# Will this change to a Trainium2 kernel pass its check?

The kernel runs 4 model parts in a row (falcon, t5enc, olmo, t5dec) on the 8 cores of one Trainium2 chip. It is written with Tile and Bass and kept as a source tree under src/, which a build step joins into one file. The check builds it, runs it in the instruction-level simulator with the race detector on, and compares the outputs with a reference. The source before the change passes.

## The change

~~~diff
--- a/src/olmo/layer.py
+++ b/src/olmo/layer.py
@@ -25,14 +25,16 @@
     def __init__(self, program, ins, out):
         super().__init__(program, ins, out, PLAN)
         self.sc, self.pr, self.pn, self.pts, self.x2ps, self.yn = {}, {}, {}, {}, {}, {}
-        self.gu, self.fs, self.gu_fresh, self.ys = {}, {}, set(), []
+        self.w, self.gu, self.fs, self.gu_fresh, self.ys = {}, {}, {}, set(), []
     def load_tables(self):
         with self.nc.allow_non_contiguous_dma(reason="rows of 128 bytes"):
             self.stream(table_loads(self), together=True, name="olmo_tables")
     def early(self):
         def attention(behind):
-            self.stream(qkv_loads(self), behind=behind, name="olmo_qkv")
-        return attention, lambda _: make_matrices(self), lambda _: self.stream(o_loads(self), name="olmo_o")
+            self.stream(qkv_loads(self, ("w_q", "w_k")), behind=behind, name="olmo_qk")
+        def values(_):
+            self.stream([*qkv_loads(self, ("w_v",)), *o_loads(self)], name="olmo_vo")
+        return attention, lambda _: make_matrices(self), values
     @contextmanager
     def exchange(self, also, slots):
         landing_tiles(self)
--- a/src/olmo/plan.py
+++ b/src/olmo/plan.py
@@ -6,17 +6,17 @@
 from src.olmo.config import F, FT, H, NT, T, YW
 TABLES = ("ca_q", "sa_q", "ca_k", "sa_k")
 PLACES = {
-    "w_q0": 20, "w_q1": 24, "w_k0": 28, "w_k1": 188, "w_v0": 192, "w_v1": 196,
+    "w_q0": 20, "w_q1": 24, "w_k0": 28, "w_k1": 188, "w_v0": 58, "w_v1": 62,
     "prob0": 20, "prob1": 21, "qh0": 23, "kh0": 23.5, "qh1": 24, "kh1": 24.5,
     "x2T": 20, **{f"hT{m}": 28 + m / 2 for m in range(FT)}, "yn0": 188, "yn1": 192,
     **{f"part{i}_{n}": 188 + 4 * i + n for i in range(NT) for n in range(4)},
     "mix_all0": 32, "mix_all1": 36, "y_all0": 40, "y_all1": 44.125, "y_own0": 48.25, "y_own1": 48.78125, "ssq_all": 49.5,
     **{f"{name}{i}": 66 + 4 * i + n for n, name in enumerate(TABLES) for i in range(NT)},
     "wd0": 58, "wd1": 66, "wd2": 148, "wd3": 196,
-    "sel4": 90.78125,
+    "sel4": 202,
     "ang": 163.0625, "gq": 203.5, "gk": 204, "ga": 95, "gm": 95.5,
     "wo0": 91, "wo1": 81.75, "late": 96,
-    **{f"w{name}{n}": at + 4 * j for n, at in enumerate((50, 58, 132, 140, 96, 104)) for j, name in enumerate("gu")},
+    **{f"w{name}{n}": at + 4 * j for n, at in enumerate((50, 124, 132, 140, 96, 104)) for j, name in enumerate("gu")},
     "wg6": 116, "wu6": 156,
 }
 SHELVES = ((0, 20), (74, 76))
@@ -25,7 +25,7 @@
 SLOTS = 7
 LATE_SLOTS = 2
 IN_FLIGHT = 4
-GATE_UP_EARLY = 4
+GATE_UP_EARLY = 2
 def name_slots(ex):
     for name in ("ssq", "mix0", "mix1", "y1"):
         ex.slot(name)
@@ -50,9 +50,9 @@
     blocks = bass.AP(ins["g_m2"], 0, [[0, P // N_CORES], [CW, N_CORES], [1, CW]])
     angles = [Load(ang, by_tile(ins[m][:, :]), ang[:, j, :, :]) for j, m in enumerate(("cos", "sin"))]
     return [*gains, Load(s.tile("gm", [P, CW]), blocks), *angles]
-def qkv_loads(s):
-    s.w, loads = {}, []
-    for m in ("w_q", "w_k", "w_v"):
+def qkv_loads(s, names):
+    loads = []
+    for m in names:
         src, s.w[m] = s.ins[m].rearrange("(r p i) n -> p r i n", p=P, i=2), {}
         for h in range(2):
             t = s.tile(f"{m}{h}", [P, 4, 2, CW])
--- a/src/t5enc/config.py
+++ b/src/t5enc/config.py
@@ -33,6 +33,6 @@
 FEED_FORWARD = """
     F0.1 X2 F0.2 F0.3 X3 O4 O5 X4 F0.4 X5 I0 Z0 G1 Z1 G2 Z2 L1 G3 Z3 D0 D1 W0 W1 L0 G4
 """
-LATE = "Z4 G5 Z5 D2 L2"
+LATE = "Z4 B0 B1 G5 Z5 D2 L2"
 LATE_ROWS = ((4, 0, 256), (5, 0, 128), (3, 0, 128), (5, 128, 256), (3, 128, 256))
 
--- a/src/t5enc/ffn.py
+++ b/src/t5enc/ffn.py
@@ -67,7 +67,7 @@
     accumulate(e, bank[:, lo:hi], hidden, first=False, each=covered_by_hid(e, i), skip_group_check=True)
     evacuate(e, "act", e.outp[i % N_OUT][:, lo:hi], bank[:, lo:hi])
 def send_out(e, i, lo, hi):
-    src = e.outp[i % N_OUT][:, lo:hi]
+    src = (e.outp[i % N_OUT] if i >= HANDED else e.handed[i])[:, lo:hi]
     e.ex.to_rank0(("rows", i), rows_view(e, i), [(slice(lo, hi), src)], own=True, settle="rows", last=hi == CW)
 def hand_out(e, i):
     halves, hidden, out = two_halves(e.next_bank()), slots(hid_view(e, i)), two_halves(e.outp[i])
@@ -76,18 +76,17 @@
         accumulate(e, halves[:, m, :], pairs, first=m == 0, last=m == 1, each=covered_by_hid(e, i), skip_group_check=True)
     plus(e, out, halves, e.xyraw[:, :, tokens(i)])
     e.spread("out", i, out_view(e, i), e.outp[i][:], settle=group_of(i))
-    rows, turned = e.outp[i + HANDED], blocks_of(e.next_bank(), 2)
+    rows, turned = e.handed[i], blocks_of(e.next_bank(), 2)
     transpose_blocks(e, turned, [out[:, m, :] for m in range(2)])
     evacuate(e, "act", rows[:].rearrange("t (q m) -> t m q", m=2), turned)
     rows_to_owners(e.ex, ("own", i), e.own_rows[:, i, :], rows[:], settle=group_of(i))
-    e.ex.to_rank0(("rows", i), rows_view(e, i), [(slice(0, CW), rows[:])], own=True, settle="rows")
 def store_out(e, i):
-    if i < HANDED:
-        e.arrive("out", i, [out_view(e, i)], hold=True)
     e.store(e.out[i * P : (i + 1) * P, :], flat(rows_view(e, i)))
-    if i == NT - 1:
-        return
-    seen = [rows_view(e, i)] + [out_view(e, i), hid_view(e, i)] * (i < HANDED)
+    if i < NT - 1:
+        let_sync_see(e, [rows_view(e, i)], one_by_one=True)
+def await_out(e, i):
+    e.arrive("out", i, [out_view(e, i)], hold=True)
+    seen = [out_view(e, i), hid_view(e, i)]
     if i == 0:
         seen += [mix_view(e, n) for n in range(NT)] + [t[:] for t in (*e.xy, *e.ssq)]
     let_sync_see(e, seen, one_by_one=True)
--- a/src/t5enc/layer.py
+++ b/src/t5enc/layer.py
@@ -11,7 +11,7 @@
 from src.t5enc.config import (
     ATTENTION, DH, FEED_FORWARD, HANDED, HAND_OVER, LATE, LATE_ROWS, NF, NT, START,
 )
-from src.t5enc.ffn import down, ffn_unit, ffn_up, hand_out, send_hid, send_out, store_out
+from src.t5enc.ffn import await_out, down, ffn_unit, ffn_up, hand_out, send_hid, send_out, store_out
 from src.t5enc.oproj import ffn_columns, ffn_row, ffn_stats, project_o, residual_t, send_xy
 from src.t5enc.plan import (
     O_BANK, PLAN, PT_BANKS, RINGS, SCRATCH, SLOTS, S_BANKS, ZONE, attention_tiles, bias_loads, down_loads,
@@ -65,7 +65,8 @@
         run(FEED_FORWARD, steps)
         return Handed([out_view(self, i) for i in range(HANDED)], own=self.own_rows)
     def late_landings(self):
-        return [*(hid_view(self, i) for i in LATE_HID), *(rows_view(self, i) for i in range(HANDED, NT))]
+        self.numbered("rows", HANDED, [P, 8, CW])
+        return [*(hid_view(self, i) for i in LATE_HID), *(rows_view(self, i) for i in range(NT))]
     def late(self, ex):
         self.ex = ex
         run(LATE, self._feed_forward_steps())
@@ -74,11 +75,15 @@
         with self.nc.named_scope("t5enc.late_rows"):
             down(self, i, lo, hi, self.bank(bank))
             send_out(self, i, lo, hi)
+        if n == 0:
+            for i in range(HANDED):
+                store_out(self, i)
         if n == len(LATE_ROWS) - 1:
             let_sync_see(self, [hid_view(self, i) for i in range(HANDED, NT)], one_by_one=True)
     def store_late_rows(self):
         for i in range(HANDED, NT):
             store_out(self, i)
+        self.ex.settle("rows")
     def _constants(self):
         nc = self.nc
         self.consts.make_late()
@@ -156,7 +161,7 @@
         def load(n):
             self.load_next[n](self.ex.arrived.get(("out", 1)))
         return {
-            "F": up, "G": unit, "Z": lambda i: send_hid(self, i), "D": dn, "W": lambda i: store_out(self, i), "L": load,
-            "I": load_down,
+            "F": up, "G": unit, "Z": lambda i: send_hid(self, i), "D": dn, "W": lambda i: await_out(self, i), "L": load,
+            "I": load_down, "B": lambda i: send_out(self, i, 0, CW),
         }
 
--- a/src/t5enc/plan.py
+++ b/src/t5enc/plan.py
@@ -19,6 +19,7 @@
     "xyp0": 89, "xyp1": 89.5, "xyp2": 90, "sq0": 90.5, "sq1": 91, "sq2": 91.5,
     "w_o": 188, "v": 196, "xres": 199.0625, "own_rows": 204.5,
     **{f"hid{n}": 76 + 1.25 * n for n in range(N_SEND)}, **{f"outp{n}": 79.75 + 0.5 * n for n in range(N_OUT)},
+    **{f"handed{n}": 86 + 0.5 * n for n in range(HANDED)}, **{f"rows{n}": 192 + 4 * n for n in range(HANDED)},
     **{f"gu{n}": 81.75 + 0.5 * n for n in range(N_GU)}, **{f"gl{n}": 83.25 + 0.25 * n for n in range(N_GU)},
     **{f"rb2_{n}": 84 + 0.5 * n for n in range(2)}, **{f"sst{n}": 85 + 0.5 * n for n in range(2)},
 }
@@ -32,8 +33,8 @@
 PT_O = PB_O + N_PB * T * 2
 SCRATCH = PT_O + N_PT * T * 2
 LATE_HID = (NT - 2, NT - 1)
-LATE_SLOTS = len(LATE_HID) + NT - HANDED + 3
-SLOTS = 3 * NT - len(LATE_HID) + len(SSQ_GROUPS) + 3 * HANDED + 3
+LATE_SLOTS = len(LATE_HID) + NT + 3
+SLOTS = 3 * NT - len(LATE_HID) + len(SSQ_GROUPS) + 2 * HANDED + 2
 def slots(landed):
     return flat(landed).rearrange("p (k t) -> p k t", t=P)
 def mix_view(e, i):
@@ -46,7 +47,7 @@
 def out_view(e, i):
     return view(e.scratch, OUT_O + 4096 * i, [8, CW])
 def rows_view(e, i):
-    return view(e.scratch, OUT_O + 4096 * (i if i >= HANDED else i + HANDED), [8, CW])
+    return view(e.scratch, OUT_O + 4096 * i, [8, CW]) if i >= HANDED else e.t[f"rows{i}"][:]
 def ssq_group(i):
     return next(n for n, group in enumerate(SSQ_GROUPS) if i in group)
 def ssq_view(e, i):
@@ -80,6 +81,7 @@
     e.gu, e.gl = e.numbered("gu", N_GU, [P, 2 * P]), e.numbered("gl", N_GU, [P, P])
     e.rb2 = e.numbered("rb2_", 2, [P, P], F32)
     e.hid, e.outp = e.numbered("hid", N_SEND, [P, NF * P]), e.numbered("outp", N_OUT, [P, CW])
+    e.handed = e.numbered("handed", HANDED, [P, CW])
     e.sst = e.numbered("sst", 2, [P, 8 * 32])
     e.tile("own_rows", [P, HANDED, CW])
 def gain_loads(e):
~~~

## Review

The diff moves w_v0, w_v1, sel4, wg1 and wu1 in PLACES of src/olmo/plan.py and cuts GATE_UP_EARLY from 4 to 2. From that hunk: which tiles lie at 50 to 66, 124 to 132 and 202 kilobytes in olmo, and how are they loaded?

~~~text
$ cat -n src/olmo/plan.py | sed -n '1,80p'
1	from concourse import bass
2	from src.common.arena import Plan, flat, view
3	from src.common.constants import mark, zero_one
4	from src.common.hw import ALU, CW, D, F32, KD, N_CORES, P
5	from src.common.stream import Load, by_tile, on_all, weight
6	from src.olmo.config import F, FT, H, NT, T, YW
7	TABLES = ("ca_q", "sa_q", "ca_k", "sa_k")
8	PLACES = {
9	    "w_q0": 20, "w_q1": 24, "w_k0": 28, "w_k1": 188, "w_v0": 192, "w_v1": 196,
10	    "prob0": 20, "prob1": 21, "qh0": 23, "kh0": 23.5, "qh1": 24, "kh1": 24.5,
11	    "x2T": 20, **{f"hT{m}": 28 + m / 2 for m in range(FT)}, "yn0": 188, "yn1": 192,
12	    **{f"part{i}_{n}": 188 + 4 * i + n for i in range(NT) for n in range(4)},
13	    "mix_all0": 32, "mix_all1": 36, "y_all0": 40, "y_all1": 44.125, "y_own0": 48.25, "y_own1": 48.78125, "ssq_all": 49.5,
14	    **{f"{name}{i}": 66 + 4 * i + n for n, name in enumerate(TABLES) for i in range(NT)},
15	    "wd0": 58, "wd1": 66, "wd2": 148, "wd3": 196,
16	    "sel4": 90.78125,
17	    "ang": 163.0625, "gq": 203.5, "gk": 204, "ga": 95, "gm": 95.5,
18	    "wo0": 91, "wo1": 81.75, "late": 96,
19	    **{f"w{name}{n}": at + 4 * j for n, at in enumerate((50, 58, 132, 140, 96, 104)) for j, name in enumerate("gu")},
20	    "wg6": 116, "wu6": 156,
21	}
22	SHELVES = ((0, 20), (74, 76))
23	PLAN = Plan(PLACES, SHELVES)
24	BEHIND = {"y0": "ssq", "part0": "mix0", "part1": "mix1", "x": "ssq"}
25	SLOTS = 7
26	LATE_SLOTS = 2
27	IN_FLIGHT = 4
28	GATE_UP_EARLY = 4
29	def name_slots(ex):
30	    for name in ("ssq", "mix0", "mix1", "y1"):
31	        ex.slot(name)
32	    for name, before in BEHIND.items():
33	        ex.share(name, before)
34	def landing_tiles(s):
35	    s.lands(s.tile("ssq_all", [4 * N_CORES, P], F32))
36	    s.mix_all = s.lands(*s.numbered("mix_all", NT, [P, N_CORES, H, P]))
37	    s.y_all = s.lands(*s.numbered("y_all", NT, [P, N_CORES, YW], F32))
38	    s.y_own = s.lands(*s.numbered("y_own", NT, [P, YW], F32))
39	    s.part_all0 = view(flat(s.y_all[0]), 0, [N_CORES, CW])
40	    s.part_all1 = [view(flat(s.y_all[1]), 1024 * n, [512]) for n in range(4)]
41	    s.x_next, s.rows1 = flat(s.mix_all[0]), flat(s.mix_all[1], keep=2)
42	def attention_tiles(s):
43	    s.make(dict(stat=[4], rsc=[4]), F32)
44	    s.make(dict(qT=[H, T], kT=[H, T]))
45	    s.v, s.sm = s.numbered("v", NT, [P, CW]), s.numbered("sm", NT, [P, 8], F32)
46	    s.qr, s.kr = s.numbered("qr", NT, [P, CW], F32), s.numbered("kr", NT, [P, CW], F32)
47	def table_loads(s):
48	    ins, ang = s.ins, s.tile("ang", [P, 2, NT, 64])
49	    gains = [on_all(s.tile(name, [P, CW]), ins[m][:]) for name, m in (("gq", "g_qn"), ("gk", "g_kn"), ("ga", "g_a2"))]
50	    blocks = bass.AP(ins["g_m2"], 0, [[0, P // N_CORES], [CW, N_CORES], [1, CW]])
51	    angles = [Load(ang, by_tile(ins[m][:, :]), ang[:, j, :, :]) for j, m in enumerate(("cos", "sin"))]
52	    return [*gains, Load(s.tile("gm", [P, CW]), blocks), *angles]
53	def qkv_loads(s):
54	    s.w, loads = {}, []
55	    for m in ("w_q", "w_k", "w_v"):
56	        src, s.w[m] = s.ins[m].rearrange("(r p i) n -> p r i n", p=P, i=2), {}
57	        for h in range(2):
58	            t = s.tile(f"{m}{h}", [P, 4, 2, CW])
59	            loads.append(Load(t, src[:, 4 * h : 4 * h + 4, :, :]))
60	            s.w[m] |= {8 * h + 2 * r + i: t[:, r, i, :] for r in range(4) for i in range(2)}
61	    return loads
62	def o_loads(s):
63	    return [weight(s, f"wo{n}", [P, KD // 2, CW], "w_o", by_tile, cut) for n, cut in enumerate((slice(0, 8), slice(8, 16)))]
64	def gate_up_loads(s):
65	    s.wgu, s.wgu_tile, loads = {}, {}, []
66	    views = [s.ins[m].rearrange("(r p i) n -> p r i n", p=P, i=2) for m in ("w_gate", "w_up")]
67	    cuts = (0, 1, 2, 3, 4, 5, 6, 8)
68	    for lo, hi in zip(cuts, cuts[1:]):
69	        for j in range(2):
70	            t = s.tile(f"w{'gu'[j]}{lo}", [P, hi - lo, 2, F])
71	            loads.append(Load(t, views[j][:, lo:hi, :, :]))
72	            for r in range(lo, hi):
73	                s.wgu[j, r], s.wgu_tile[j, r] = t[:, r - lo, :, :], t
74	    return loads
75	def down_loads(s):
76	    s.wd = s.numbered("wd", 4, [P, 2, D])
77	    src = by_tile(s.ins["w_down"][:, :])
78	    return [Load(s.wd[q], src[:, 2 * q : 2 * q + 2, :]) for q in range(4)]
79	def make_matrices(s):
80	    each = [dict(base=-4 * r, pattern=[[-1, 4]], step=1) for r in range(N_CORES)]
~~~

It showed wd3 at 196, gq at 203.5, wd0 at 58 and old sel4 at 90.78125, with w_v0 and w_v1 loaded by qkv_loads as [P, 4, 2, CW]. The diff adds rows0 and rows1 at 192 and 196 and handed0 and handed1 from 86 in src/t5enc/plan.py: which t5enc tiles lie there?

~~~text
$ cat -n src/t5enc/plan.py | sed -n '1,80p'
1	from concourse import bass
2	from src.common.arena import KB, Plan, flat, view
3	from src.common.hw import CW, D, F32, KD, P
4	from src.common.stream import Load, by_partition
5	from src.t5enc.config import DH, FC, HANDED, HEADS, NB, NF, NT, STRIP, T
6	N_SN, N_PB, N_PT = 2, 4, 8
7	N_XY = 3
8	N_GU = 3
9	N_SEND = 3
10	SSQ_GROUPS = ((0,), (1,), (2, 3), (4, 5))
11	N_OUT = 4
12	PLACES = {
13	    **{f"xy{i}": 32 + 4 * i for i in range(NT)},
14	    "w_k": 92, "w_q": 100, "w_v": 108, "w_d": 96, "ssq_in0": 92, "ssq_in1": 92.5, "ssq_in2": 93, "ssq_in3": 94,
15	    "zone": 116, "late_zone": 140.03125, "scratch": 164,
16	    "w_u": 0, "kt": 20, "qt": 23, "rb": 26, "xs": 29, "w_g": 56,
17	    **{f"bias{h}": 76 + 2.75 * h for h in range(HEADS)},
18	    "junk": 87, "mixq0": 87, "mixq1": 87.5, "mixt0": 88, "mixt1": 88.5,
19	    "xyp0": 89, "xyp1": 89.5, "xyp2": 90, "sq0": 90.5, "sq1": 91, "sq2": 91.5,
20	    "w_o": 188, "v": 196, "xres": 199.0625, "own_rows": 204.5,
21	    **{f"hid{n}": 76 + 1.25 * n for n in range(N_SEND)}, **{f"outp{n}": 79.75 + 0.5 * n for n in range(N_OUT)},
22	    **{f"gu{n}": 81.75 + 0.5 * n for n in range(N_GU)}, **{f"gl{n}": 83.25 + 0.25 * n for n in range(N_GU)},
23	    **{f"rb2_{n}": 84 + 0.5 * n for n in range(2)}, **{f"sst{n}": 85 + 0.5 * n for n in range(2)},
24	}
25	SHELVES = ((202.0625, 203.5),)
26	PLAN = Plan(PLACES, SHELVES)
27	RINGS = dict(start=(3, 4, 5, 6, 7, 0, 1, 2), attention=(3,), hand_over=(4, 5, 6, 7, 3), feed_forward=range(8))
28	PT_BANKS, O_BANK, S_BANKS = (0, 1), 2, (4, 6)
29	ZONE, LATE_ZONE, HID, XYRAW_O = 24 * KB + 32, 23 * KB, 10 * KB, 20 * KB
30	SN_O = OUT_O = 0
31	PB_O = SN_O + N_SN * T * 4
32	PT_O = PB_O + N_PB * T * 2
33	SCRATCH = PT_O + N_PT * T * 2
34	LATE_HID = (NT - 2, NT - 1)
35	LATE_SLOTS = len(LATE_HID) + NT - HANDED + 3
36	SLOTS = 3 * NT - len(LATE_HID) + len(SSQ_GROUPS) + 3 * HANDED + 3
37	def slots(landed):
38	    return flat(landed).rearrange("p (k t) -> p k t", t=P)
39	def mix_view(e, i):
40	    zone, at = (e.late_zone, HID * i) if i < 2 else (e.zone, 4 * KB * (i - 2))
41	    return view(zone, at, [8, 2 * P])
42	def xy_view(e, i):
43	    return e.xy[i][:].rearrange("p (r c) -> p r c", r=8)
44	def hid_view(e, i):
45	    return view(e.zone if i // 2 % 2 else e.late_zone, HID * (i % 2), [8, NF * P])
46	def out_view(e, i):
47	    return view(e.scratch, OUT_O + 4096 * i, [8, CW])
48	def rows_view(e, i):
49	    return view(e.scratch, OUT_O + 4096 * (i if i >= HANDED else i + HANDED), [8, CW])
50	def ssq_group(i):
51	    return next(n for n, group in enumerate(SSQ_GROUPS) if i in group)
52	def ssq_view(e, i):
53	    n = ssq_group(i)
54	    view = e.ssq[n][:].rearrange("p (r k c) -> p r k c", r=8, c=32)
55	    return view[:, :, SSQ_GROUPS[n].index(i), :]
56	def first_tiles(e):
57	    e.w_qkv = e.tiles(("w_q", "w_k", "w_v"), [P, KD, CW])
58	    e.tile("g_a", [P, KD])
59	    e.tile("g_m", [P, 2])
60	def attention_tiles(e):
61	    e.make(dict(zone=[ZONE // 2], late_zone=[LATE_ZONE // 2], scratch=[SCRATCH // 2]))
62	    e.xt, e.xyraw = view(e.zone, 0, [KD, T]), view(e.late_zone, XYRAW_O, [2, T])
63	    e.bias = e.numbered("bias", HEADS, [P, STRIP])
64	    e.make(dict(
65	        junk=[D], xs=[NT, CW], qt=[2, T], kt=[2, T], v=[NT, HEADS, DH + 1], xres=[2, T], w_o=[KD, CW], w_g=[KD, FC],
66	        w_u=[KD, FC], flip=[P], split=[2 * NT], split2=[2 * NT],
67	    ))
68	    e.make(dict(
69	        rb=[T], g_af=[KD], ssx=[NT], rstd=[NT], ssq2=[8 * NT], rstd2=[NT], nmax=[2 * 2 * NT],
70	        rinv=[NT * HEADS],
71	    ), F32)
72	    e.ssqcol = e.numbered("ssqcol", 2, [P, 32])
73	    e.ssqrow = [e.tile(f"ssqrow{n}", [P, 32 * len(group)]) for n, group in enumerate(SSQ_GROUPS)]
74	def exchange_tiles(e):
75	    e.xy = e.numbered("xy", NT, [P, 16 * P])
76	    e.ssq = [e.tile(f"ssq_in{n}", [P, 8 * 32 * len(group)]) for n, group in enumerate(SSQ_GROUPS)]
77	    e.mixq, e.mixt = e.numbered("mixq", 2, [P, CW]), e.numbered("mixt", 2, [P, 2 * P])
78	    e.xyp, e.sq = e.numbered("xyp", N_XY, [P, 2 * P]), e.numbered("sq", N_XY, [P, 2 * P])
79	    e.tile("w_d", [P, 8 * NF, CW])
80	    e.gu, e.gl = e.numbered("gu", N_GU, [P, 2 * P]), e.numbered("gl", N_GU, [P, P])
~~~

It showed v placed at 196, xres at 199.0625 and w_o at 188, under the new rows1 and rows0, w_g at 56, under the new w_v0, and sst1 at 85.5 and mixq0 at 87, on either side of the new handed tiles. From the hunk on FEED_FORWARD and LATE in src/t5enc/config.py, which src/t5enc/layer.py runs: in which order do the steps W, B, L, Z and D run?

~~~text
$ cat -n src/t5enc/layer.py | sed -n '20,99p'
20	from src.t5enc.qkv import project_qk, project_v, row_broadcast, row_stats, transpose_x
21	class Encoder(Layer):
22	    def __init__(self, program, ins, out):
23	        super().__init__(program, ins, out, PLAN)
24	        self.ffn_steps = Steps(self.tc, "ffn", GATED)
25	    def use_banks(self, phase, tiles=None):
26	        tiles = tiles or {n: self.bank(n) for n in range(8) if n in RINGS[phase]}
27	        self.next_bank = Ring(tiles[n] for n in RINGS[phase]).next
28	    def spread(self, kind, i, dst, src, settle=None):
29	        self.ex.broadcast((kind, i), dst, src, settle=settle, **COLUMNS)
30	    def arrive(self, kind, i, tiles, hold=False):
31	        return self.ex.arrive((kind, i), tiles, hold=hold)
32	    def load_first(self):
33	        first_tiles(self)
34	        with self.nc.allow_non_contiguous_dma(reason="256 gains, 2 per partition"):
35	            self.stream(gain_loads(self), together=True, name="t5enc_gains")
36	        self.stream(qkv_loads(self), name="t5enc_qkv")
37	    def start(self, x):
38	        self.x = x.tiles
39	        attention_tiles(self)
40	        self.use_banks("start")
41	        self._constants()
42	        exponents(self, self.junk[:, 0:1], self.consts.ident[:, 0:1])
43	        self.stream([*bias_loads(self), *up_loads(self)], name="t5enc_up")
44	        run(START, self._start_steps())
45	        exchange_tiles(self)
46	        self._late_constants()
47	    def exchange(self):
48	        self.lands(*(mix_view(self, i) for i in range(2)))
49	        self.lands(self.zone[:, ZONE // 2 - 16 :], self.scratch[:, SCRATCH // 2 - 16 :])
50	        self.lands(*self.xy, *self.ssq, self.own_rows)
51	        return self.block(SLOTS)
52	    def attention(self):
53	        self.pt_bank, self.o_bank = [self.bank(n) for n in PT_BANKS], self.bank(O_BANK)
54	        self.use_banks("attention")
55	        self.s = [self.bank(n, (P, 1024)) for n in S_BANKS]
56	        run(ATTENTION, self._attention_steps())
57	    def feed_forward(self, *load_next):
58	        self.load_next, self.hid_ex = load_next, {}
59	        banks = [self.bank(n) for n in range(8)]
60	        self.pt_bank, self.o_bank = [banks[n] for n in PT_BANKS], banks[O_BANK]
61	        steps = self._attention_steps() | self._feed_forward_steps()
62	        self.use_banks("hand_over", banks)
63	        run(HAND_OVER, steps)
64	        self.use_banks("feed_forward", banks)
65	        run(FEED_FORWARD, steps)
66	        return Handed([out_view(self, i) for i in range(HANDED)], own=self.own_rows)
67	    def late_landings(self):
68	        return [*(hid_view(self, i) for i in LATE_HID), *(rows_view(self, i) for i in range(HANDED, NT))]
69	    def late(self, ex):
70	        self.ex = ex
71	        run(LATE, self._feed_forward_steps())
72	    def late_rows(self, n, bank):
73	        i, lo, hi = LATE_ROWS[n]
74	        with self.nc.named_scope("t5enc.late_rows"):
75	            down(self, i, lo, hi, self.bank(bank))
76	            send_out(self, i, lo, hi)
77	        if n == len(LATE_ROWS) - 1:
78	            let_sync_see(self, [hid_view(self, i) for i in range(HANDED, NT)], one_by_one=True)
79	    def store_late_rows(self):
80	        for i in range(HANDED, NT):
81	            store_out(self, i)
82	    def _constants(self):
83	        nc = self.nc
84	        self.consts.make_late()
85	        for col in self.ssqcol:
86	            nc.vector.memset(col[:], 0.0)
87	        nc.vector.memset(self.v[:, :, :, DH : DH + 1], 1.0)
88	        nc.vector.tensor_copy(self.g_af[:], self.g_a[:])
89	    def _late_constants(self):
90	        nc = self.nc
91	        for i in range(NT):
92	            own_columns(self, "gpsimd", self.xs[:, i, :], self.x[i])
93	        for ssq in self.ssq:
94	            nc.gpsimd.memset(ssq[:], 0.0)
95	        zero_one(self, self.flip, base=1 - P, pattern=[[1, P]], step=1)
96	    def _start_steps(self):
97	        evacs = []
98	        return {
99	            "T": lambda i: transpose_x(self, i),
~~~

The first pages showed LATE_SLOTS and SLOTS as counts in src/t5enc/plan.py, which the diff changes. Where in src/ are to_rank0, settle and slot defined, and where is late_landings called?

~~~text
$ grep -rnE 'def (to_rank0|settle|slot|share|arrive|spread|rows_to_owners|lands|store)\b|late_landings|LATE_SLOTS|\bSLOTS\b|\.settle\(|store_late_rows|late_row\b|LateEx' src
src/schedule.py:5:from src.olmo.plan import LATE_SLOTS as LATE_SLOTS_OLMO
src/schedule.py:10:from src.t5enc.plan import LATE_SLOTS
src/schedule.py:38:    with olmo.exchange(t5enc.late_landings(), LATE_SLOTS):
src/schedule.py:48:            olmo.hidden(store_late=t5enc.store_late_rows, load_next=t5dec.load_first)
src/schedule.py:53:    with t5dec.exchange(olmo.late_landings(), LATE_SLOTS_OLMO):
src/common/handover.py:12:def rows_to_owners(ex, name, dst, src, settle=None):
src/common/routes.py:11:def share(index, width):
src/common/exchange.py:18:    def slot(self, name):
src/common/exchange.py:22:    def share(self, name, other):
src/common/exchange.py:93:    def arrive(self, name, tiles, *, rank=None, hold=False):
src/common/exchange.py:103:    def settle(self, name):
src/common/exchange.py:120:    def to_rank0(
src/common/exchange.py:146:            self.settle(name)
src/common/program.py:47:    def lands(self, *tiles):
src/common/program.py:69:    def store(self, dst, src):
src/common/planner.py:117:    def settle(self, name, group, sent, us, prio):
src/common/planner.py:119:        return self.op(name, {"pool": (0.1, lambda: self.ex.settle(group))}, [wait], prio, scope=name)
src/t5dec/layer.py:13:    PLAN, SLOTS, attention_tiles, cross_loads, down, first_loads, hidden_loads, landing_tiles, more_loads,
src/t5dec/layer.py:37:        return self.block(SLOTS + slots)
src/t5dec/layer.py:48:        self.ex.settle("shared")
src/t5dec/plan.py:20:SLOTS = 3 + 4 + 1 + 5 + 4 + 1 + 2
src/t5dec/ffn.py:66:    def store(lo, hi):
src/olmo/layer.py:18:    GATE_UP_EARLY, IN_FLIGHT, PLAN, SLOTS, attention_tiles, down_loads, gate_up_loads, landing_tiles,
src/olmo/layer.py:40:        with self.block(SLOTS + slots):
src/olmo/layer.py:167:        self.ex.settle("part")
src/olmo/layer.py:175:    def late_landings(self):
src/olmo/final.py:37:    def store(lo, hi):
src/olmo/plan.py:25:SLOTS = 7
src/olmo/plan.py:26:LATE_SLOTS = 2
src/falcon/output.py:24:    def store():
src/falcon/output.py:31:        k.settle("settle_y", "y", a, 6.0, 8.5)
src/falcon/layer.py:49:                after.append(self.settle(f"settle_h2_{s - 1}", "h2", self.h2_in[s - 1], 8.0, 8.5))
src/falcon/qkv.py:118:        k.x_read.append(k.settle(f"settle_{tag}", tag, share[tag], 22.0, 8.5))
src/t5enc/layer.py:17:    O_BANK, PLAN, PT_BANKS, RINGS, SCRATCH, SLOTS, S_BANKS, ZONE, attention_tiles, bias_loads, down_loads,
src/t5enc/layer.py:28:    def spread(self, kind, i, dst, src, settle=None):
src/t5enc/layer.py:30:    def arrive(self, kind, i, tiles, hold=False):
src/t5enc/layer.py:51:        return self.block(SLOTS)
src/t5enc/layer.py:67:    def late_landings(self):
src/t5enc/layer.py:79:    def store_late_rows(self):
src/t5enc/plan.py:35:LATE_SLOTS = len(LATE_HID) + NT - HANDED + 3
(42 lines in all)
~~~

It showed to_rank0, settle and arrive defined in src/common/exchange.py, lines 93 to 146, and late_landings used at src/schedule.py:38. The step order stands in the diff's hunk of src/t5enc/config.py; the last uses of v, xres and w_o were not shown, and stay open. How do slots and settle groups work in exchange.py?

~~~text
$ cat -n src/common/exchange.py | sed -n '1,80p'
1	from contextlib import contextmanager
2	from concourse import bass
3	from src.common.arena import flat
4	from src.common.hw import ENG, N_CORES, WHOLE_CHIP
5	from src.common.routes import arms, engines_to, mask_of
6	COLUMNS = dict(repeat="R p f -> S p R f")
7	ROWS = dict(repeat="R p f -> S (R p) f")
8	SPREAD = dict(repeat="R (i j) f -> S (R i) (j f)", sizes={"i": 16, "j": 8})
9	TO_OWNERS = dict(rearrange="R (S t) c -> S (t R) c")
10	class Group:
11	    def __init__(self, slot):
12	        self.slot, self.due, self.sources = slot, [0] * N_CORES, [[] for _ in range(N_CORES)]
13	class Exchange:
14	    def __init__(self, tc, cc, number):
15	        self.tc, self.nc, self.cc, self.number = tc, tc.nc, cc, number
16	        self._free, self._slots, self._groups, self._due = iter(cc.sems), {}, {}, {}
17	        self.arrived = {}
18	    def slot(self, name):
19	        if name not in self._slots:
20	            self._slots[name] = next(self._free)
21	        return self._slots[name]
22	    def share(self, name, other):
23	        self._slots[name] = self._slots[other]
24	    def _owe(self, name, counts):
25	        due = self._due.setdefault(name, [0] * N_CORES)
26	        for rank, count in counts:
27	            due[rank] += count
28	    def _group(self, name):
29	        if name not in self._groups:
30	            self._groups[name] = Group(self.slot(("settle", name)))
31	        return self._groups[name]
32	    def _key(self, name):
33	        return f"sent{self.number}" + ("" if name is None else f".{name}")
34	    def covered(self, inst, name=None):
35	        reason = "the arrivals cover this core's own block"
36	        self.tc.declare_no_dep(inst.ins, group=self._key(name), reason=reason)
37	        return inst
38	    def broadcast(self, name, dst, src, *, settle=None, **pattern):
39	        group = self._group(settle) if settle else None
40	        count = self.cc.remote_dma_broadcast_einops(
41	            dst, src, remote_sem=self.slot(name), local_sem=group and group.slot, **pattern
42	        )
43	        self._owe(name, [(rank, count) for rank in range(N_CORES)])
44	        for rank in range(N_CORES) if group else ():
45	            group.due[rank] += self.nc.gpsimd.remote_dma_broadcast_local_sem_inc
46	            group.sources[rank].append(src)
47	        for key in (self._key(None), self._key(name)):
48	            self.tc.add_to_no_dep_group(key, self.cc.last_trigger.ins)
49	    def gather(self, name, dst, src, *, settle=None, **pattern):
50	        self.broadcast(name, dst, src, settle=settle, **pattern)
51	        self.arrive(name, [dst])
52	    def _post(self, arm, name, moves, group):
53	        to = [[(*arm.to(rank, engines), dst) for rank, dst in dsts] for engines, _, dsts in moves]
54	        local = group and group.slot
55	        if len(moves) == 1 and len(to[0]) == 1:
56	            (engines, src, _), [[(pnc, rid, dst)]] = moves[0], to
57	            return self.cc.remote_dma(
58	                dst, src, remote_sem=self.slot(name), local_sem=local, pid=pnc, routing_id=rid,
59	                dma_engine_mask=mask_of(engines),
60	            )
61	        return self.cc.remote_dma_fused(
62	            [
63	                bass.RemoteDMATransfer(
64	                    dma_engine_mask=mask_of(engines), srcs=[src],
65	                    dsts=[bass.Dst(dst, rid=rid, pnc=pnc, write_sem=self.slot(name).sem) for pnc, rid, dst in dsts],
66	                )
67	                for (engines, src, _), dsts in zip(moves, to)
68	            ],
69	            local_sem=local,
70	        )
71	    def send(self, name, plan, *, settle=None, apart=False):
72	        group = self._group(settle) if settle else None
73	        plans = [plan(rank) for rank in range(N_CORES)]
74	        for rank, moves in enumerate(plans):
75	            used = [e for lane, _, _ in moves for e in lane]
76	            assert len(used) == len({*used}), (rank, used)
77	            for lane, src, dsts in moves:
78	                self._owe(name, [(to, len(lane)) for to, _ in dsts])
79	                if group:
80	                    group.due[rank] += len(lane)
~~~

It showed that each slot takes one semaphore from cc.sems and each settle group takes one more, with due counts kept per rank. The body of to_rank0 and settle lies further on. How do to_rank0's own and last arguments and settle order sources, and when is the group's semaphore waited on?

~~~text
$ cat -n src/common/exchange.py | sed -n '81,160p'
81	                    group.sources[rank].append(src)
82	        for arm in arms(self.tc):
83	            if plans[arm.rank]:
84	                sent = self._post(arm, name, plans[arm.rank], group)
85	                if apart:
86	                    self.tc.declare_no_dep(sent.ins, group=self._key(None), reason="it shares no bytes with them")
87	    def deliver(self, name, plan, tiles, **how):
88	        self.send(name, plan, **how)
89	        self.arrive(name, tiles)
90	    @property
91	    def last_send(self):
92	        return self.cc.last_trigger
93	    def arrive(self, name, tiles, *, rank=None, hold=False):
94	        due = self._due[name]
95	        if rank is None:
96	            assert len({*due}) == 1 and due[0], (name, due)
97	        count = due[rank or 0]
98	        marker = self.cc.wait_inc(self.slot(name), count, acquire=[t[:] for t in tiles], block_collective=hold)
99	        if rank is None:
100	            del self._due[name]
101	        self.arrived[name] = marker
102	        return marker
103	    def settle(self, name):
104	        group = self._groups[name]
105	        due, sources = group.due, group.sources
106	        group.due, group.sources = [0] * N_CORES, [[] for _ in range(N_CORES)]
107	        if len({*due}) == 1:
108	            every = []
109	            for ap in (ap for one in sources for ap in one):
110	                if not any(ap is one for one in every):
111	                    every.append(ap)
112	            if due[0]:
113	                self.cc.wait_inc(group.slot, due[0], acquire_for_writing=every, block_collective=True)
114	            return
115	        for arm in arms(self.tc):
116	            if due[arm.rank]:
117	                self.cc.wait_inc(
118	                    group.slot, due[arm.rank], acquire_for_writing=sources[arm.rank], block_collective=True
119	                )
120	    def to_rank0(
121	        self, name, tile, pieces, cuts=((0, N_CORES),), *, store=None, own=False, lanes=None, settle=None,
122	        engines=(ENG.Pool,), last=True,
123	    ):
124	        slot_of = {rank: (name, n) for n, (lo, hi) in enumerate(cuts) for rank in range(lo, hi)}
125	        lanes = lanes or [engines_to(rank, 0) for rank in range(N_CORES)]
126	        group = self._group(settle) if settle else None
127	        senders = range(0 if own else 1, N_CORES)
128	        for rank in senders:
129	            self._owe(slot_of[rank], [(0, len(pieces) * len(lanes[rank]))])
130	            for _, src in pieces if group else ():
131	                group.due[rank] += len(lanes[rank])
132	                group.sources[rank].append(src)
133	        for arm in arms(self.tc, engines):
134	            for cols, src in pieces if arm.rank in senders else ():
135	                move = (lanes[arm.rank], src, [(0, tile[:, arm.rank, cols])])
136	                self._post(arm, slot_of[arm.rank], [move], group)
137	            for n, (lo, hi) in enumerate(cuts) if arm.rank == 0 and last else ():
138	                if any(self._due.get((name, n), ())):
139	                    self.arrive((name, n), [tile[:, lo:hi, :]], rank=0)
140	                if store:
141	                    store(lo, hi)
142	        for n in range(len(cuts)) if last else ():
143	            self._due.pop((name, n), None)
144	    def close(self):
145	        for name in self._groups:
146	            self.settle(name)
147	        assert not self._due, f"never awaited: {self._due}"
148	        assert next(self._free, None) is None, "more slots than names"
149	@contextmanager
150	def opened(program, slots, landings):
151	    tc = program.tc
152	    program.blocks += 1
153	    with tc.collective(replica_groups=WHOLE_CHIP, sems=slots, shared_outs=[t[:] for t in landings]) as cc:
154	        ex = Exchange(tc, cc, program.blocks)
155	        yield ex
156	        ex.close()
157	def gather_slots(ex, name, dst, src, settle=None):
158	    ex.gather(name, flat(dst), flat(src), settle=settle, **SPREAD)
~~~

It showed that settle waits through cc.wait_inc with block_collective, that to_rank0 calls arrive for rank 0, without hold, when last is set, and that close at line 144 asserts that no slot is left over. From the hunk at the early method of src/olmo/layer.py: where do w_v and the gate loads run?

~~~text
$ cat -n src/olmo/layer.py | sed -n '24,103p'
24	class Olmo(Layer):
25	    def __init__(self, program, ins, out):
26	        super().__init__(program, ins, out, PLAN)
27	        self.sc, self.pr, self.pn, self.pts, self.x2ps, self.yn = {}, {}, {}, {}, {}, {}
28	        self.gu, self.fs, self.gu_fresh, self.ys = {}, {}, set(), []
29	    def load_tables(self):
30	        with self.nc.allow_non_contiguous_dma(reason="rows of 128 bytes"):
31	            self.stream(table_loads(self), together=True, name="olmo_tables")
32	    def early(self):
33	        def attention(behind):
34	            self.stream(qkv_loads(self), behind=behind, name="olmo_qkv")
35	        return attention, lambda _: make_matrices(self), lambda _: self.stream(o_loads(self), name="olmo_o")
36	    @contextmanager
37	    def exchange(self, also, slots):
38	        landing_tiles(self)
39	        self.lands(*also)
40	        with self.block(SLOTS + slots):
41	            name_slots(self.ex)
42	            yield
43	    def qkv(self, x):
44	        self.xT, self.xown = [t.rearrange("p (k t) -> p k t", t=P) for t in x.tiles], x.own
45	        attention_tiles(self)
46	        self.gate_up = gate_up_loads(self)
47	        self.stream(self.gate_up[:GATE_UP_EARLY], in_flight=IN_FLIGHT, name="olmo_gate_up")
48	        self.nc.scalar.preload_act_table_set("natural_log_exp_and_others")
49	        q0 = self.bank(0, [P, CW], F32, "q0")
50	        project(self, q0, "w_q", 0)
51	        negated_sines(self)
52	        v = self.vps = [self.bank(4 + i, [P, CW], F32, f"v{i}") for i in range(NT)]
53	        sum_squares(self, q0, 0, 0)
54	        for i in range(NT):
55	            rope_tables(self, i, "q", self.gq[:])
56	            rope_tables(self, i, "k", self.gk[:])
57	        rotate(self, q0, "q", 0, self.qr[0])
58	        project_rotate(self, 1, 0, 2)
59	        project_rotate(self, 0, 1, 1)
60	        project_rotate(self, 1, 1, 3)
61	        project(self, v[0], "w_v", 0, range(0, 4))
62	        send_statistics(self, 6)
63	        project(self, v[0], "w_v", 0, range(4, KD))
64	        evacuate(self, "act", self.v[0][:], v[0][:])
65	    def attention(self, fill):
66	        fill(0, 7)
67	        qk_scales(self, 6)
68	        for i in range(NT):
69	            scale_keys(self, i)
70	        for i in range(NT):
71	            scale_queries(self, i)
72	        open_scores(self, 0, (2, 3))
73	        project(self, self.vps[1], "w_v", 1, range(0, 5))
74	        heads_T(self, self.kh0, self.kT, 0, 0, "dve")
75	        heads_T(self, self.qh0, self.qT, 0, 1, "act")
76	        heads_T(self, self.kh1, self.kT, 1, 4, "dve")
77	        heads_T(self, self.qh1, self.qT, 1, 7, "act")
78	        scores(self, 0)
79	        open_scores(self, 1, (6, 0))
80	        scores(self, 1)
81	        row_max(self, 0, 0)
82	        row_max(self, 0, 1)
83	        exponents(self, 0, 0)
84	        exponents(self, 0, 1)
85	        row_max(self, 1, 0)
86	        project(self, self.vps[1], "w_v", 1, range(5, 11))
87	        self.keep_warm(1, 1)
88	        normalize(self, 0, 0)
89	        normalize(self, 0, 1)
90	        exponents(self, 1, 0)
91	        row_max(self, 1, 1)
92	        exponents(self, 1, 1)
93	        probs_T(self, 0, (4, 1))
94	        mix_heads(self, 0, (2, 3))
95	        project(self, self.vps[1], "w_v", 1, range(11, KD))
96	        evacuate(self, "act", self.v[1][:], self.vps[1][:])
97	        self.tile("x2T", [P, KD, T])
98	        self.keep_warm(1, 0)
99	        normalize(self, 1, 0)
100	        normalize(self, 1, 1)
101	        probs_T(self, 1, (4, 5))
102	        mix_heads(self, 1, (6, 7))
103	        make_late_matrices(self)
~~~

It showed w_v read by project from olmo's qkv at line 61 to attention at line 95. The diff puts sel4 at 202, over the end of xres: where are sel4 and the load steps used?

~~~text
$ grep -rnE 'sel4|e\.(flip|xres|rstd2|g_m|g_a|split2|w_o|v)\b|late_rows|store_late|down_loads\(s|F0\.|Z4|"yn|"part\{|part\{i|part\{n|olmo\.(late|hidden|ffn|attention|qkv|exchange|early)' src
src/schedule.py:37:            x = t5enc.feed_forward(*olmo.early())
src/schedule.py:38:    with olmo.exchange(t5enc.late_landings(), LATE_SLOTS):
src/schedule.py:41:        with stage("olmo.qkv"):
src/schedule.py:42:            olmo.qkv(x)
src/schedule.py:43:        with stage("olmo.attention"):
src/schedule.py:44:            olmo.attention(t5enc.late_rows)
src/schedule.py:46:            olmo.output_projection(t5enc.late_rows)
src/schedule.py:47:        with stage("olmo.hidden"):
src/schedule.py:48:            olmo.hidden(store_late=t5enc.store_late_rows, load_next=t5dec.load_first)
src/schedule.py:53:    with t5dec.exchange(olmo.late_landings(), LATE_SLOTS_OLMO):
src/schedule.py:54:        with stage("olmo.late_rows"):
src/schedule.py:55:            olmo.late_rows(t5dec.ex)
src/olmo/layer.py:7:from src.olmo.attention import (
src/olmo/layer.py:12:from src.olmo.ffn import down, down_late_last, finish_hidden, gate_up, gate_up_open
src/olmo/layer.py:21:from src.olmo.qkv import (
src/olmo/layer.py:113:        loads = [*self.gate_up[GATE_UP_EARLY:], *down_loads(self)]
src/olmo/layer.py:116:    def hidden(self, store_late, load_next):
src/olmo/layer.py:119:        store_late()
src/olmo/layer.py:138:        self.part = [self.tiles([f"part{i}_{n}" for n in range(4)], [P, 512]) for i in range(NT)]
src/olmo/layer.py:177:    def late_rows(self, ex):
src/olmo/plan.py:11:    "x2T": 20, **{f"hT{m}": 28 + m / 2 for m in range(FT)}, "yn0": 188, "yn1": 192,
src/olmo/plan.py:12:    **{f"part{i}_{n}": 188 + 4 * i + n for i in range(NT) for n in range(4)},
src/olmo/plan.py:16:    "sel4": 90.78125,
src/olmo/plan.py:75:def down_loads(s):
src/olmo/plan.py:81:    zero_one(s, s.tile("sel4", [4 * N_CORES, 4], F32), *each)
src/olmo/attention.py:10:    sums_over_ranks(s, ps[:], s.ssq_all[:], s.sel4[:])
src/olmo/oproj.py:33:    yn = s.yn[i] = s.tile(f"yn{i}", [P, N_CORES, CW])
src/falcon/mlp.py:49:    part = k.at("part", [P, width], BF, f"part{s}_{i}_{lo}", plus=((3 * s + i - 1) * DC + lo) * 2)
src/t5enc/config.py:31:    A8 M3 A9 N4 P10 Y3 P11 X1 M4 A10 A11 F0.0 N5 O2 O3 M5
src/t5enc/config.py:34:    F0.1 X2 F0.2 F0.3 X3 O4 O5 X4 F0.4 X5 I0 Z0 G1 Z1 G2 Z2 L1 G3 Z3 D0 D1 W0 W1 L0 G4
src/t5enc/config.py:36:LATE = "Z4 G5 Z5 D2 L2"
src/t5enc/layer.py:72:    def late_rows(self, n, bank):
src/t5enc/layer.py:74:        with self.nc.named_scope("t5enc.late_rows"):
src/t5enc/layer.py:79:    def store_late_rows(self):
src/t5enc/layer.py:155:            self.stream(down_loads(self), behind=self.first_hidden, name="t5enc_down")
src/t5enc/plan.py:87:    return [Load(e.g_a, e.ins["g_a"][:].rearrange("(p j) -> p j", p=P)), Load(e.g_m, columns)]
src/t5enc/plan.py:95:    loads = [Load(e.w_o, src, e.w_o[:].rearrange("p (r j) n -> p r j n", j=2))]
src/t5enc/attention.py:35:        mix_values(e, out, (pt[:, tokens(b)] for b in range(NT)), (e.v[:, b, h, :] for b in range(NT)))
src/t5enc/attention.py:43:    transpose_out(e, blocks_of(e.next_bank(), 2), out, blocks, ident=e.flip[:])
src/t5enc/qkv.py:13:    transpose_gained(e, banks, out, e.x[i], e.g_a, e.g_af, acts=4 if i < 2 else 2)
(47 lines in all)
~~~

It showed sel4 as [32, 4] float32 read at src/olmo/attention.py:10, the LATE order, and late_rows passed as fill at src/schedule.py:44 and 46; xres's readers were not shown. The gate loads that follow GATE_UP_EARLY start at src/olmo/layer.py:113: do they and the matmuls on them come before or after the last late row and the stores of rows?

~~~text
$ cat -n src/olmo/layer.py | sed -n '103,182p'
103	        make_late_matrices(self)
104	    def output_projection(self, fill):
105	        x_part(self, 0, (0, 1))
106	        fill(1, 6)
107	        fill(2, 7)
108	        o_project(self, 0, (4, 5))
109	        o_project(self, 1, (4, 5))
110	        x_part(self, 1, (6, 7))
111	        fill(3, 5)
112	        fill(4, 5)
113	        loads = [*self.gate_up[GATE_UP_EARLY:], *down_loads(self)]
114	        self.stream(loads, behind=self.ex.arrived["y0"], in_flight=IN_FLIGHT, name="olmo_down")
115	        keep_warm_in(self, self.x2ps[1, 0][:], 3)
116	    def hidden(self, store_late, load_next):
117	        y_norm(self, 0)
118	        y_parts(self, 0, (2, 3))
119	        store_late()
120	        early, late = range(0, 4), range(4, 8)
121	        gate_up_open(self, early)
122	        gate_up(self, early, range(0, 2), slice(0, P))
123	        y_norm(self, 1)
124	        y_parts(self, 1, (4, 5))
125	        gate_up(self, early, range(0, 2), slice(P, T))
126	        gate_up_open(self, late)
127	        gate_up(self, late, range(0, 2))
128	        gate_up(self, range(0, 8), range(2, 14))
129	        load_next()
130	        self.nc.scalar.preload_act_table_set("silu_and_others")
131	        finish_hidden(self, range(14, KD))
132	        for i in range(NT):
133	            self.ex.broadcast("yown", self.y_own[i][:], self.ys[i][:], settle="part", **TO_OWNERS)
134	        self.ex.arrive("yown", self.y_own, hold=True)
135	    def down_product(self, load_more):
136	        self.nc.scalar.preload_act_table_set("natural_log_exp_and_others")
137	        self.tile("late", [P, 4, CW], F32)
138	        self.part = [self.tiles([f"part{i}_{n}" for n in range(4)], [P, 512]) for i in range(NT)]
139	        down_late_last(self, 0, (0, 1, 2), (0, 1, 2))
140	        for n in range(4):
141	            if n == 3:
142	                down(self, 0, n, (n,))
143	            send_partials(self, 0, n, "part0")
144	        load_more(self.ex.last_send)
145	        self.ex.arrive("part0", [self.part_all0])
146	        down(self, 1, 0, (5,))
147	        send_partials(self, 1, 0, "part1")
148	        own_rows(self, 4)
149	        down(self, 1, 1, (6,))
150	        send_partials(self, 1, 1, "part1")
151	        down(self, 1, 2, (7, 2))
152	        send_partials(self, 1, 2, "part1")
153	        self.ex.arrive("part1", self.part_all1[:3])
154	        for part in range(2):
155	            down(self, 1, 3, (5, 3), part)
156	            send_partials(self, 1, 3, "part13", slice(part * CW, (part + 1) * CW))
157	        self.ex.arrive("part13", self.part_all1[3:])
158	    def final_rows(self, begin_next, load_more):
159	        begin_next(0)
160	        y0 = self.bank(2, [P, CW], F32, "y0")
161	        add_partials(self, y0)
162	        square_rows(self, y0[:], 0)
163	        rows0 = self.tile("rows0", [P, CW])
164	        norm_and_add(self, 0, 0, rows0[:])
165	        rows_to_all(self.ex, "x", self.x_next, rows0[:])
166	        load_more(self.ex.last_send)
167	        self.ex.settle("part")
168	        self.store(self.out[0:P, :], self.x_next)
169	        begin_next(1)
170	        fo = self.bank(3, [P, CW], F32, "fo")
171	        fold_partials(self, fo)
172	        square_rows(self, fo[:], 1)
173	        norm_and_add(self, 1, 4, self.rows1[:, 0, :])
174	        return Handed([self.x_next], arrival=self.ex.arrived["x"])
175	    def late_landings(self):
176	        return [self.rows1]
177	    def late_rows(self, ex):
178	        self.ex = ex
179	        rows_to_rank0(self)
~~~

It showed fill(3, 5) and fill(4, 5) at lines 111 and 112 ahead of the loads at line 114, the gate_up matmuls and y_norm after that, and store_late at line 119. From the grep, lands and store stand at src/common/program.py:47 and 69: what becomes of a landing, and does every core store its rows?

~~~text
$ cat -n src/common/program.py | sed -n '22,100p'
22	    ):
23	        program = Program(tc, sbuf, psum)
24	        yield program
25	        program.arena.close()
26	class Layer:
27	    def __init__(self, program, ins, out, plan):
28	        self.program, self.tc, self.nc = program, program.tc, program.nc
29	        self.ins, self.out, self.t, self.landings = ins, out, {}, []
30	        self.consts, self.ids, self.stream = program.consts, program.ids, program.stream
31	        self.room = Room(program.arena, plan)
32	    def __getattr__(self, name):
33	        try:
34	            return self.__dict__["t"][name]
35	        except KeyError:
36	            raise AttributeError(f"neither an attribute nor a tile: {name}") from None
37	    def tile(self, name, shape, dtype=BF, **where):
38	        self.t[name] = self.room.tile(name, shape, dtype, **where)
39	        return self.t[name]
40	    def tiles(self, names, shape, dtype=BF):
41	        return [self.tile(name, shape, dtype) for name in names]
42	    def numbered(self, name, n, shape, dtype=BF):
43	        return self.tiles([f"{name}{i}" for i in range(n)], shape, dtype)
44	    def make(self, shapes, dtype=BF):
45	        for name, shape in shapes.items():
46	            self.tile(name, [P, *shape], dtype)
47	    def lands(self, *tiles):
48	        self.landings += tiles
49	        return tiles[0] if len(tiles) == 1 else list(tiles)
50	    def bank(self, key, shape=(P, 512), dtype=F32, name=None):
51	        return self.room.bank(key, shape, dtype, name)
52	    covers = False
53	    ex = None
54	    def products(self, out, pairs, **how):
55	        return products.accumulate(self, out, pairs, each=self.ex.covered if self.covers and self.ex else None, **how)
56	    def project(self, out, w, x, columns=(0, 1), **how):
57	        for n, m in enumerate(columns):
58	            last = self.products(out[:, n, :], products.onto_columns(w, x, m), **how)
59	        return last
60	    def transpose(self, ps, out, blocks, split=(("dve", 0),)):
61	        products.transpose_out(self, ps, out, blocks, split)
62	    def keep_warm(self, n, bank):
63	        products.keep_warm(self, self.bank(bank, [P, 4, P], name="warm")[:], n)
64	    def scoped(self, tag, emit):
65	        def run(*args):
66	            with self.nc.named_scope(tag):
67	                return emit(*args)
68	        return run
69	    def store(self, dst, src):
70	        on_rank0(self.tc, (ENG.SP,), lambda: self.nc.sync.dma_start(out=dst, in_=src))
71	    @contextmanager
72	    def block(self, slots):
73	        landings, self.landings = self.landings, []
74	        with exchange.opened(self.program, slots, landings) as self.ex:
75	            yield
~~~

It showed that store runs on rank 0 through the SP queue and that landings become shared_outs of the collective; how an overlapped place is taken over was not shown, and Layer.tile calls Room.tile. The diff lays rows1 over v and xres and sel4 over xres: how does src/common/arena.py place a tile there?

~~~text
$ cat -n src/common/arena.py | sed -n '1,80p'
1	from src.common.hw import BF, F32, P, size_of, width
2	KB = 1024
3	SBUF_BYTES = 212_832
4	CONST_BYTES = 2_112
5	TOP = SBUF_BYTES - CONST_BYTES
6	BANKS, BANK_BYTES = 8, 2048
7	LINE = 32
8	def at_kb(kb):
9	    at = int(kb * KB)
10	    assert at == kb * KB and at % LINE == 0, kb
11	    return at
12	def lines(size):
13	    return -(-size // LINE) * LINE
14	class Arena:
15	    def __init__(self, sbuf, psum):
16	        self.sbuf, self.psum, self.rooms = sbuf, psum, []
17	    def tile(self, name, shape, dtype, at, limit=TOP):
18	        size = width(shape, dtype)
19	        assert 0 <= at and at + size <= limit, f"{name}: {at} + {size} is beyond {limit}"
20	        return self.sbuf.tile(list(shape), dtype, name=name, offset=at)
21	    def bank(self, index, shape=(P, 512), dtype=F32, name="bank"):
22	        assert 0 <= index and index * BANK_BYTES + width(shape, dtype) <= BANKS * BANK_BYTES, (name, index)
23	        return self.psum.tile(list(shape), dtype, name=name, offset=index * BANK_BYTES)
24	    def close(self):
25	        for room in self.rooms:
26	            stale = room.places.keys() - room.taken
27	            assert not stale, f"places that nobody took: {sorted(stale)}"
28	class Ring:
29	    def __init__(self, members):
30	        self.members, self.turn = list(members), -1
31	    def next(self):
32	        self.turn = (self.turn + 1) % len(self.members)
33	        return self.members[self.turn]
34	class Plan:
35	    def __init__(self, places, shelves=(), rings=None):
36	        self.places, self.shelves, self.rings = places, shelves, rings or {}
37	        for lo, hi in shelves:
38	            assert at_kb(lo) < at_kb(hi) <= TOP, (lo, hi)
39	class Room:
40	    def __init__(self, arena, plan):
41	        self.arena, self.plan, self.places = arena, plan, plan.places
42	        self.shelves = [[at_kb(lo), at_kb(hi)] for lo, hi in plan.shelves]
43	        self.rings = {name: Ring(banks) for name, banks in plan.rings.items()}
44	        self.shelved, self.turns, self.taken = {}, {}, set()
45	        arena.rooms.append(self)
46	    def _shelve(self, name, size):
47	        for shelf in self.shelves:
48	            if shelf[0] + size <= shelf[1]:
49	                shelf[0] += size
50	                return shelf[0] - size
51	        raise AssertionError(f"no shelf has {size} bytes for {name}: {self.shelves}")
52	    def tile(self, name, shape, dtype=BF, *, place=None, plus=0, bufs=1):
53	        size, key = lines(width(shape, dtype)), place or name
54	        self.taken.add(key)
55	        if key in self.places:
56	            at = at_kb(self.places[key]) + plus
57	            for lo, hi in self.plan.shelves:
58	                assert at + bufs * size <= at_kb(lo) or at >= at_kb(hi), f"{name} reaches into the shelf {lo}..{hi}"
59	        else:
60	            if key not in self.shelved:
61	                self.shelved[key] = self._shelve(key, bufs * size)
62	            at = self.shelved[key]
63	        if bufs > 1:
64	            at += self.turns.setdefault(key, Ring(range(bufs))).next() * size
65	        return self.arena.tile(name, shape, dtype, at)
66	    def bank(self, key, shape=(P, 512), dtype=F32, name=None):
67	        index = self.rings[key].next() if key in self.rings else key
68	        return self.arena.bank(index, shape, dtype, name or f"bank{index}")
69	def view(tile, offset, shape, dtype=BF):
70	    unit, size = size_of(tile.dtype), width([P, *shape], dtype)
71	    assert offset % unit == 0 and size % unit == 0, (offset, size)
72	    part = tile[:, offset // unit : (offset + size) // unit]
73	    if dtype != tile.dtype:
74	        part = part.bitcast(dtype)
75	    if len(shape) == 1:
76	        return part
77	    names = "abcd"[: len(shape)]
78	    return part.rearrange(f"p ({' '.join(names)}) -> p {' '.join(names)}", **dict(zip(names[1:], shape[1:])))
79	def flat(ap, keep=1):
80	    names = "abcdef"[: len(ap.shape)]
~~~

It showed that Room.tile places a tile at a fixed offset through sbuf.tile and asserts alignment, bounds and shelves; the library's takeover was not shown. From send_out, hand_out and group_of in the diff: which names and settle groups does t5enc use?

~~~text
$ grep -rnE 'xres|settle=|def group_of|spread\(|e\.v\b|e\.w_o\b|arrive\(|send_out\(|hand_out\(|hid_ex|e\.sst\b|w_g\b|return .*(LATE|HANDED)|if i [<>]=? HANDED' src/t5enc
src/t5enc/layer.py:28:    def spread(self, kind, i, dst, src, settle=None):
src/t5enc/layer.py:29:        self.ex.broadcast((kind, i), dst, src, settle=settle, **COLUMNS)
src/t5enc/layer.py:30:    def arrive(self, kind, i, tiles, hold=False):
src/t5enc/layer.py:31:        return self.ex.arrive((kind, i), tiles, hold=hold)
src/t5enc/layer.py:58:        self.load_next, self.hid_ex = load_next, {}
src/t5enc/layer.py:66:        return Handed([out_view(self, i) for i in range(HANDED)], own=self.own_rows)
src/t5enc/layer.py:68:        return [*(hid_view(self, i) for i in LATE_HID), *(rows_view(self, i) for i in range(HANDED, NT))]
src/t5enc/layer.py:76:            send_out(self, i, lo, hi)
src/t5enc/layer.py:117:            "H": lambda i: self.arrive("mix", i, [mix_view(self, i)], hold=True),
src/t5enc/layer.py:147:                self.arrive("xy", NT - 1, [self.xy[NT - 1]], hold=True)
src/t5enc/layer.py:149:            if i < HANDED:
src/t5enc/layer.py:150:                hand_out(self, i)
src/t5enc/layer.py:153:            send_out(self, i, 0, CW)
src/t5enc/plan.py:16:    "w_u": 0, "kt": 20, "qt": 23, "rb": 26, "xs": 29, "w_g": 56,
src/t5enc/plan.py:20:    "w_o": 188, "v": 196, "xres": 199.0625, "own_rows": 204.5,
src/t5enc/plan.py:49:    return view(e.scratch, OUT_O + 4096 * (i if i >= HANDED else i + HANDED), [8, CW])
src/t5enc/plan.py:65:        junk=[D], xs=[NT, CW], qt=[2, T], kt=[2, T], v=[NT, HEADS, DH + 1], xres=[2, T], w_o=[KD, CW], w_g=[KD, FC],
src/t5enc/plan.py:83:    e.sst = e.numbered("sst", 2, [P, 8 * 32])
src/t5enc/plan.py:95:    loads = [Load(e.w_o, src, e.w_o[:].rearrange("p (r j) n -> p r j n", j=2))]
src/t5enc/plan.py:97:        for t, name in ((e.w_u, "w_up"), (e.w_g, "w_gate")):
src/t5enc/attention.py:35:        mix_values(e, out, (pt[:, tokens(b)] for b in range(NT)), (e.v[:, b, h, :] for b in range(NT)))
src/t5enc/attention.py:44:    e.spread("mix", i, mix_view(e, i), e.mixt[i % 2][:])
src/t5enc/attention.py:46:        e.arrive("mix", i, [mix_view(e, i)])
src/t5enc/ffn.py:15:    for n, w in enumerate((e.w_g, e.w_u)):
src/t5enc/ffn.py:35:        s.at("products", NF): [e.w_g, e.w_u, e.xy[i]],
src/t5enc/ffn.py:42:        done[s.at("multiplied", 2)] = [e.ssq[ssq_group(i + 1)], e.sst[(i + 1) % 2]]
src/t5enc/ffn.py:49:def group_of(i):
src/t5enc/ffn.py:54:    e.spread("hid", i, hid_view(e, i), e.hid[i % N_SEND][:], settle=group_of(i))
src/t5enc/ffn.py:56:    e.ex.covered(e.arrive("hid", i, [hid_view(e, i)]), ("hid", i))
src/t5enc/ffn.py:57:    e.hid_ex[i] = e.ex
src/t5enc/ffn.py:59:    return lambda product: e.hid_ex[i].covered(product, ("hid", i))
src/t5enc/ffn.py:69:def send_out(e, i, lo, hi):
src/t5enc/ffn.py:71:    e.ex.to_rank0(("rows", i), rows_view(e, i), [(slice(lo, hi), src)], own=True, settle="rows", last=hi == CW)
src/t5enc/ffn.py:72:def hand_out(e, i):
src/t5enc/ffn.py:78:    e.spread("out", i, out_view(e, i), e.outp[i][:], settle=group_of(i))
src/t5enc/ffn.py:82:    rows_to_owners(e.ex, ("own", i), e.own_rows[:, i, :], rows[:], settle=group_of(i))
src/t5enc/ffn.py:83:    e.ex.to_rank0(("rows", i), rows_view(e, i), [(slice(0, CW), rows[:])], own=True, settle="rows")
src/t5enc/ffn.py:85:    if i < HANDED:
src/t5enc/ffn.py:86:        e.arrive("out", i, [out_view(e, i)], hold=True)
src/t5enc/qkv.py:42:    return lambda: evacuate(e, "dve", e.v[:, b, :, 0:DH], heads, gain=e.rstd[:, b : b + 1])
(49 lines in all)
~~~

It showed no settle="rows" sender beyond send_out and hand_out at ffn.py:71 and 83, within the 40 printed of 49 lines, and W's arrival at ffn.py:86. Readers of xres and the library's takeover were not shown and stay open. Does the changed kernel pass with these orders?

## Verdict

1. The change sends rows 0 and 1 in olmo's exchange (B0, B1), from new tiles handed into new landings rows0 and rows1; w_v, sel4, wg1 and wu1 move.
2. Landings at 192 and 196 lie over w_o, v and xres. late_landings enters shared_outs (exchange.py:153) after feed_forward (schedule.py:37-38). Their later neighbours yn1 and wd3 come after fill(1) to fill(4) (olmo/layer.py:105-123), and rows are stored at fill(0) (line 66).
3. Slots: SLOTS loses rows 0, rows 1 and settle rows (29 to 26); LATE_SLOTS gains two (9 to 11), as close (exchange.py:148) needs.
4. settle("rows") at store_late (layer.py:119) follows the last send; close then finds due 0 and waits for nothing (exchange.py:103-114).
5. w_v at 58 lies in w_g; L2 stands after G5 in LATE. wd0 at 58 is loaded at line 114, after w_v's last product at line 95.
6. The greatest risk is a cycle: wg1 and wu1 at 124 lie in zone, read until the last late row. GATE_UP_EARLY of 2 moves them to line 114, after fill(4, 5), with gate_up called from line 122 on: no cycle.
7. sel4 is 16 bytes at 202, inside xres. Readers of xres were not printed, so this stays open; they are likely done before L1. The library's takeover of overlapping tiles was not read either. Likely passes.

Forecast: passes.

## The check

~~~text
tile_stack_falcon_t5_olmo_t5dec_b.py: 49 modules, 3284 lines
Relative error of output 0 in the simulator: 4.741e-03
Relative error of output 1 in the simulator: 6.352e-03
Relative error of output 2 in the simulator: 7.202e-03
Relative error of output 3 in the simulator: 8.168e-03
1 passed
~~~

## What the pass rests on

The check printed 1 passed, so the forecast held; xres's readers were not shown in it. The separate handed buffers come from the hunk in hand_out. Where in the library does wait_inc's acquire_for_writing stand?

~~~text
$ grep -rnE 'acquire_for_writing|block_collective|def wait_inc|def remote_dma\b|def release_tile|waiting for tile slot' lib/concourse
(library or docs, not printed)
~~~

The result pointed to lib/concourse/tile.py lines 607 to 806 and to lib/concourse/open_sends.py:656 for waits and open sends, so the page on the collective is read there. Does a writer of a send's source that has no wait before it race, get ordered, or get refused?

~~~text
$ cat -n lib/concourse/tile.py | sed -n '600,679p'
(library or docs, not printed)
~~~

Lines 600 to 679 showed that a send counted on a local slot leaves its completion untracked by Tile, and that announcing it with a wait_inc on that slot which names the sources is left to the kernel. The grep pointed at src/t5enc/layer.py:149 to 153 for the D step. Does anything in the D step before send_out make D2's write wait for the sends of B0?

~~~text
$ cat -n src/t5enc/layer.py | sed -n '134,172p'
134	                ffn_stats(self, 0)
135	            activate, gate = ffn_up(self, i, j)
136	            if j == 0:
137	                ffn_row(self, 0)
138	            later.pop()()
139	            activate()
140	            later.append(gate)
141	            if j == 2:
142	                ffn_columns(self, 1)
143	                ffn_stats(self, 1)
144	            if j == NF - 1:
145	                self.first_hidden = later.pop()()
146	        def unit(i):
147	            ffn_row(self, i)
148	            ffn_unit(self, i)
149	            if i + 1 < NT:
150	                ffn_stats(self, i + 1)
151	            if i == 2:
152	                self.arrive("xy", NT - 1, [self.xy[NT - 1]], hold=True)
153	        def dn(i):
154	            if i < HANDED:
155	                hand_out(self, i)
156	                return
157	            down(self, i, 0, CW)
158	            send_out(self, i, 0, CW)
159	        def load_down(_):
160	            self.stream(down_loads(self), behind=self.first_hidden, name="t5enc_down")
161	        def load(n):
162	            self.load_next[n](self.ex.arrived.get(("out", 1)))
163	        return {
164	            "F": up, "G": unit, "Z": lambda i: send_hid(self, i), "D": dn, "W": lambda i: await_out(self, i), "L": load,
165	            "I": load_down, "B": lambda i: send_out(self, i, 0, CW),
166	        }
~~~

The handed tiles are guarded by settle at store_late_rows before load_next runs t5dec.load_first, by src/schedule.py:48. Which t5dec places lie at 79 to 88 kilobytes, over handed and outp?

~~~text
$ grep -rnE '\b(7[0-9]|8[0-9])(\.[0-9]+)?\b' src/t5dec/plan.py
9:    "wcv": 20, "wo": 87, "wcq": 58, "wco": 66, "wd4": 87, "wd5": 89.5, "cs_pT2": 60, "cs_pT3": 62,
14:    "g_a_row": 84, "g_c_row": 84, "g_m_row": 84.5,
15:    "mix1_all": 0, "u1_all": 4, "mix2_all": 8, "u2_all": 12, "outg": 16, "hid_all": 74,
~~~

The lines showed that D2 runs down and then send_out without a wait on B0's sends; they showed no t5dec tile placed exactly at 86, and other t5dec lines were not printed. Do the separate handed buffers carry the safety, or may rows 0 and 1 lie in outp[2] and outp[3] as before?

Step B0 now sends rows 0 in the same exchange in which D2 evacuates into outp[2] on the Activation engine. The send counts on the slot of group rows, so Tile tracks nothing of its completion, and settle("rows") in store_late_rows comes after D2. The separate handed tiles keep D2 and the late row 3 off the bytes being sent. With rows 0 and 1 back in outp[2] and outp[3], the write of D2 has no order after the read by B0's send, and the race detector should report it.

~~~diff
--- a/src/t5enc/ffn.py
+++ b/src/t5enc/ffn.py
@@ -67,7 +67,7 @@
     accumulate(e, bank[:, lo:hi], hidden, first=False, each=covered_by_hid(e, i), skip_group_check=True)
     evacuate(e, "act", e.outp[i % N_OUT][:, lo:hi], bank[:, lo:hi])
 def send_out(e, i, lo, hi):
-    src = (e.outp[i % N_OUT] if i >= HANDED else e.handed[i])[:, lo:hi]
+    src = e.outp[i if i >= HANDED and i < N_OUT else (i % N_OUT if i >= HANDED else i + HANDED)][:, lo:hi]
     e.ex.to_rank0(("rows", i), rows_view(e, i), [(slice(lo, hi), src)], own=True, settle="rows", last=hi == CW)
 def hand_out(e, i):
     halves, hidden, out = two_halves(e.next_bank()), slots(hid_view(e, i)), two_halves(e.outp[i])
@@ -76,7 +76,7 @@
         accumulate(e, halves[:, m, :], pairs, first=m == 0, last=m == 1, each=covered_by_hid(e, i), skip_group_check=True)
     plus(e, out, halves, e.xyraw[:, :, tokens(i)])
     e.spread("out", i, out_view(e, i), e.outp[i][:], settle=group_of(i))
-    rows, turned = e.handed[i], blocks_of(e.next_bank(), 2)
+    rows, turned = e.outp[i + HANDED], blocks_of(e.next_bank(), 2)
     transpose_blocks(e, turned, [out[:, m, :] for m in range(2)])
     evacuate(e, "act", rows[:].rearrange("t (q m) -> t m q", m=2), turned)
     rows_to_owners(e.ex, ("own", i), e.own_rows[:, i, :], rows[:], settle=group_of(i))
~~~

Data race: the race detector should report a RaceCondition on outp2 (or outp3), between the Activation write of D2 or of the late row 3 and the remote send of rows 0 or 1 that reads the tile.

~~~text
tile_stack_falcon_t5_olmo_t5dec_b.py: 49 modules, 3284 lines
E   concourse.bass_interp.WorkerRaceCondition: Worker process crashed during simulation: 1 (exit code 1), 5 (exit code 1), 7 (exit code 1), 8 (exit code 1)
E   Worker 1 raised bass_rust.RaceCondition: Single-core race (core 0)
E   WRITE(outp2_13646) without proper synchronization with prior op READ(outp2_13646) that updates collective_6_88 to 96, but this WRITE only waited on collective_6_88 >= 80. The prior op reads the source of core 0's remote-DMA group 64: 1 of 1 directions arrived; core 0 semaphore 128: arrival value 64, this WRITE is ordered after 48 (semaphore values counted in increments since the start of the program). The prior op is SDMA packets on hostgen queue block 1 (after this core's REBASE #1) engines 0,1,2,3,4,5,6,7,8,9,10,11,12,13,14,15 (#64 on engine 0).
E   Prior Instruction I-15987 :  PL RemoteDMAHostgenTriggerAnt wait:S[monotonic_255]>=R[Pool_monotonic_255_cnt] out=[dt.bfloat16@rows0_15967_set:[[2048, 128], [1, 256]]] in=[dt.bfloat16@outp2_13646_set:[[256, 128], [1, 256]]] local_sem_update=SyncUpdate(sync_type='semaphore', id=127, ant_name='collective_6_88', update_mode='sem-add-imm', update_value=16, update_reg=None) dma_engine_masks=[65535] alu_ops=[0] n_srcs=[1] n_dsts=[1] dst_core_ids=[4] dst_routing_ids=[0] dst_write_sems=[128] dst_write_sem_names=['collective_7_88'] src_core_ids=[256] src_read_sems=[256] src_read_sem_names=['']  layer=timed_kernel/t5enc.late
E   Current Instruction I-16806 : ACT TensorCopy wait:S[PE_88]>=3638 out=[dt.bfloat16@outp2_13646_set:[[256, 128], [1, 256]]] in=[dt.float32@bank4_14389_set:[[512, 128], [1, 256]]]  update:S[Activation_88]++1 layer=timed_kernel/t5enc.late
E   Prior READ AP: PhysicalAccessPattern(ap=[[256, 128], [1, 256]], offset=0, dtype=dt.bfloat16, dynamic_ap_info=None, memref='outp2_13646', memsetref='outp2_13646_set', shape_register=None, bass_ap=None)
E   Current WRITE AP: PhysicalAccessPattern(ap=[[256, 128], [1, 256]], offset=0, dtype=dt.bfloat16, dynamic_ap_info=None, memref='outp2_13646', memsetref='outp2_13646_set', shape_register=None, bass_ap=None)
E   Shadow view of prior READ:2830
E   Shadow view of current WRITE:2830
E   Prior Instruction Traceback:
E     File "test_sim_stack_falcon_t5_olmo_t5dec_b.py", line 1161, in test_tile_stack_falcon_t5_olmo_t5dec_b
E       _rtest()
E     File "test_sim_stack_falcon_t5_olmo_t5dec_b.py", line 867, in test_tile_stack_falcon_t5_olmo_t5dec_b
E       _ret = tile_stack_falcon_t5_olmo_t5dec_b_kernel(tc, ins, outs)
E     File "src/main.py:7, in tile_stack_falcon_t5_olmo_t5dec_b_kernel
E       schedule__run(program, ins, outs)
E     File "src/schedule.py:40, in schedule__run
E       t5enc.late(olmo.ex)
E     File "src/t5enc/layer.py:72, in late
E       common_order__run(t5enc_config__LATE, self._feed_forward_steps())
E     File "src/common/order.py:5, in common_order__run
E       steps[step[0]](*map(int, step[1:].split(".")))
E     File "src/t5enc/layer.py:165, in <lambda>
E       "I": load_down, "B": lambda i: t5enc_ffn__send_out(self, i, 0, common_hw__CW),
E     File "src/t5enc/ffn.py:71, in t5enc_ffn__send_out
E       e.ex.to_rank0(("rows", i), t5enc_plan__rows_view(e, i), [(slice(lo, hi), src)], own=True, settle="rows", last=hi == common_hw__CW)
E     File "src/common/exchange.py:136, in to_rank0
E       self._post(arm, slot_of[arm.rank], [move], group)
E     File "src/common/exchange.py:57, in _post
E       return self.cc.remote_dma(
E     File "concourse/tile.py", line 1128, in remote_dma
E   Current Instruction Traceback:
E     File "test_sim_stack_falcon_t5_olmo_t5dec_b.py", line 1161, in test_tile_stack_falcon_t5_olmo_t5dec_b
E       _rtest()
E     File "test_sim_stack_falcon_t5_olmo_t5dec_b.py", line 867, in test_tile_stack_falcon_t5_olmo_t5dec_b
E       _ret = tile_stack_falcon_t5_olmo_t5dec_b_kernel(tc, ins, outs)
E     File "src/main.py:7, in tile_stack_falcon_t5_olmo_t5dec_b_kernel
E       schedule__run(program, ins, outs)
E     File "src/schedule.py:40, in schedule__run
...
E     File "src/common/products.py:51, in common_products__evacuate
E       return act.copy(out, src)
E   caused by RuntimeError: in instruction I-16806: OpDebugInfo(OpDebugInfoData { op_name: None, tensorizer_id: None, filename: Some("tile_stack_falcon_t5_olmo_t5dec_b.py"), lineno: Some(483), bass_funcname: Some("common_products__evacuate"), kernel_name: Some("test_tile_stack_falcon_t5_olmo_t5dec_b:timed_kernel/t5enc.late"), 
E   (The other workers' errors are in this exception's `raised`, and on stderr.)
1 failed
~~~

## Why

In the changed kernel, B0 and B1 send rows 0 and 1 from handed0 and handed1, while D2 later writes outp2 in the same exchange. Those sends count their completion on the slot of group "rows", settled in store_late_rows, after D2. With the rows back in outp2 and outp3, the race detector reported a RaceCondition on core 0: D2's Activation write to outp2 had waited only for collective_6_88 >= 80, while B0's send, which reads outp2, brings it to 96. This bears out the separate tiles; the runs do not isolate the moved landings, slot counts, sel4, w_v or GATE_UP_EARLY. In these runs, writing outp2 before the settle of a send reading it failed; the source before the change, settling that send at the close of its exchange, and the version sending from handed tiles passed.

Read before the verdict: src/olmo/plan.py:1-80, src/t5enc/plan.py:1-80, src/t5enc/layer.py:20-99, src/common/exchange.py:1-80, src/common/exchange.py:81-160, src/olmo/layer.py:24-103, src/olmo/layer.py:103-182, src/common/program.py:22-100, src/common/arena.py:1-80.
